# Will this change to a Trainium2 kernel pass its check?

The kernel runs 3 model parts in a row (pe, gru, lumina) on the 8 cores of one Trainium2 chip. It is written with Tile and Bass and kept as a source tree under src/, which a build step joins into one file. The check builds it, runs it in the instruction-level simulator with the race detector on, and compares the outputs with a reference. The source before the change passes.

## The change

~~~diff
--- a/src/common/consts.py
+++ b/src/common/consts.py
@@ -2,10 +2,10 @@
 from src.common.arena import BF, F32
 ALU = mybir.AluOpType
 AX = mybir.AxisListType
-MATS = ("ident", "rot", "head_mean", "pick0", "pick1")
+MATS = ("ident", "rot", "head_mean")
 FOLDS = ("mix2", "mix4")
 PLAN = {
-    "cst": ("D", 0, (128, 5, 128), BF),
+    "cst": ("D", 0, (128, 3, 128), BF),
     "ident32": ("D", 1280, (128, 128), F32),
     "gmix": ("D", 1792, (128, 2, 128), F32),
     "mhalf": ("D", 2816, (128, 16), F32),
@@ -37,12 +37,6 @@
         nc.vector.tensor_scalar(self.rot[:, 0::2], i32[:, 1::2], -1.0, None, ALU.mult)
     def sums(self, nc):
         i32, v = self.ident32, nc.vector
-        for pick in (self.pick0, self.pick1):
-            v.memset(pick[:, 0:32], 0.0)
-        with nc.allow_low_precision("sums of one 1 and zeros"):
-            by16 = i32[:, :].rearrange("p (j m) -> p m j", j=8)
-            for pick, at in ((self.pick0, 0), (self.pick1, 16)):
-                v.tensor_reduce(out=pick[:, at : at + 16], in_=by16, axis=AX.X, op=ALU.add)
         for mix, n in ((self.mix2, 2), (self.mix4, 4)):
             w = 128 // n
             v.tensor_reduce(out=mix[:, 0:w], in_=i32[:, :].rearrange("p (j m) -> p m j", j=n), axis=AX.X, op=ALU.add)
--- a/src/common/exchange.py
+++ b/src/common/exchange.py
@@ -13,21 +13,20 @@
         body()
         n = cc.remote_dma_broadcast_einops(recv, send, remote_sem=cc.sems[0], repeat=pattern)
         return cc.wait_inc(cc.sems[0], n, acquire=[recv], block_collective=hold)
-def publish(tc, sends, wholes, stream="outputs", body=nothing):
-    with tc.collective(replica_groups=ALL, shared_outs=wholes, sems=1, stream=stream) as cc:
-        body()
-        n = 0
-        for recv, send, pattern, sizes in sends:
-            n += cc.remote_dma_broadcast_einops(recv, send, remote_sem=cc.sems[0], repeat=pattern, sizes=sizes)
-        cc.wait_inc(cc.sems[0], n, acquire=wholes)
 class Wire:
     def __init__(self, tc, name):
-        self.name = name
+        self.name, self.n = name, 0
         self.came, self.left = (tc.alloc_semaphore(f"{name}_{x}") for x in ("came", "left"))
-    def send(self, tc, recv, send, **pattern):
-        with tc.tile_critical(name=f"send_{self.name}", done={(self.left, 16): [recv, send]}):
-            tc.nc.gpsimd.remote_dma_broadcast_einops(recv, send, remote_sem=self.came, local_sem=self.left, **pattern)
+    def put(self, nc, recv, send, **pattern):
+        nc.gpsimd.remote_dma_broadcast_einops(recv, send, remote_sem=self.came, local_sem=self.left, **pattern)
+        self.n += 16
+    def send(self, tc, *pairs, **pattern):
+        done = {}
+        with tc.tile_critical(name=f"send_{self.name}", done=done):
+            for recv, send in pairs:
+                self.put(tc.nc, recv, send, **pattern)
+            done[(self.left, self.n)] = list({x.tensor.name: x.tensor.ap() for pair in pairs for x in pair}.values())
     def need(self, *engines):
         for engine in engines:
-            engine.wait_ge(self.came, 16)
+            engine.wait_ge(self.came, self.n)
 
--- a/src/lumina/load.py
+++ b/src/lumina/load.py
@@ -1,3 +1,4 @@
+from concourse import bass
 from src.common import rope
 from src.lumina import config as c
 def cond(nc, t, ins, stream):
@@ -21,7 +22,11 @@
     k["lcs"] = [x for j, name in enumerate(("lumina_cos", "lumina_sin")) for x in rope.load(stream, sp, ins[name], t["lcs"], j, ((0, 2),))]
     return k
 def mlp_down(nc, t, ins, stream):
-    return {"lw_down": [stream.load(nc.sync, t["lw_down"][:, :, :], ins["lumina_w_down"].rearrange("(c p) n -> p c n", p=128))]}
+    w = ins["lumina_w_down"].rearrange("(c p) n -> p c n", p=128)
+    return {"lw_down": [stream.load(nc.sync, t["lw_down"][:, 16 * i : 16 * i + 16, :], w[:, 16 * i : 16 * i + 16, :]) for i in range(2)]}
+def own_mod5(nc, t, every, pid):
+    flat = every.rearrange("r o f -> (r o f)")[5 * c.D : 6 * c.D].unsqueeze(0)
+    nc.sync.dma_start(out=t["lm5row"][:, :], in_=flat[:, bass.ds(pid * 192, 192)])
 def gate_up(nc, t, ins, stream, i):
     name, m = ("gate", "up")[i % 2], i // 2
     w = ins["lumina_w_" + name].rearrange("(c p) n -> p c n", p=128)
@@ -33,6 +38,6 @@
         return [stream.load(nc.sync, t["lw_oa"][:, four, :], w[0:128, four, :])]
     return [stream.load(nc.sync, t["lw_ob"][64 * odd : 64 * odd + 64, :, :], w[128:192, odd::2, :]) for odd in range(2)]
 def rows(nc, t, every, stream):
-    flat = every.rearrange("r o f -> (r o f)")[2 * c.D : 6 * c.D]
-    return {"mod_rows": [stream.load(nc.sync, t["lmods"][:, :, :], flat.rearrange("(j g f) -> g j f", j=4, g=4))]}
+    flat = every.rearrange("r o f -> (r o f)")[2 * c.D : 5 * c.D]
+    return {"mod_rows": [stream.load(nc.sync, t["lmods"][:, 0:3, :], flat.rearrange("(j g f) -> g j f", j=3, g=4))]}
 
--- a/src/lumina/mlp.py
+++ b/src/lumina/mlp.py
@@ -1,52 +1,50 @@
 from concourse import mybir
+from src.common.exchange import Wire
 from src.lumina import config as c
 AF = mybir.ActivationFunctionType
 ALU = mybir.AluOpType
-BLOCKS = range(3)
-def hidden(nc, a, t, s, stream, tk, k, first=0):
+PIECES = range(4)
+def wires(tc):
+    return [Wire(tc, f"hid{j}") for j in PIECES]
+def hidden(nc, a, t, s, stream, tk, k):
     if k == 0:
         for ticket in tk["lw_gu"]:
             stream.need(nc.tensor, ticket)
     u, m = k // 4, k % 4
-    s.sg.wait(nc.tensor, k - first - 1)
-    s.hd.wait(nc.tensor, k - first - 1)
+    s.sg.wait(nc.tensor, k - 1)
+    s.hd.wait(nc.tensor, k - 1)
     for i, name in enumerate(("lw_gate", "lw_up")):
         out = a.bank(2 * (k % 2) + i, 128).rearrange("p (s i) -> p s i", s=8)
         for ch in range(c.K):
             last = nc.tensor.matmul(out, lhsT=t[name][:, ch, 128 * m : 128 * m + 128], rhs=t["lh2_all"][:, :, ch, 16 * u : 16 * u + 16], start=ch == 0, stop=ch == c.K - 1)
         s.pg.up(last)
-def part(t, name, k):
-    return t[name][:, k % 4, 128 * (k // 4) : 128 * (k // 4) + 128]
-def silu(nc, a, t, s, k, first=0):
-    s.pg.wait(nc.scalar, 2 * (k - first) + 1)
-    s.sg.up(nc.scalar.activation(part(t, "lsg", k), a.bank(2 * (k % 2), 128), AF.Silu))
-def multiply(nc, a, t, s, k, first=0):
-    s.sg.wait(nc.vector, k - first + 1)
-    s.pg.wait(nc.vector, 2 * (k - first) + 2)
-    s.hd.up(nc.vector.tensor_tensor(out=part(t, "lhid", k), in0=a.bank(2 * (k % 2) + 1, 128), in1=part(t, "lsg", k), op=ALU.mult))
-def down(nc, a, t, s, stream, tk, u, n, ms=range(4)):
+def gate(t, k):
+    return t["lsg"][:, k % 4, 128 * (k // 4) : 128 * (k // 4) + 128]
+def silu(nc, a, t, s, k):
+    s.pg.wait(nc.scalar, 2 * k + 1)
+    s.sg.up(nc.scalar.activation(gate(t, k), a.bank(2 * (k % 2), 128), AF.Silu))
+def multiply(nc, a, t, s, k):
+    s.sg.wait(nc.vector, k + 1)
+    s.pg.wait(nc.vector, 2 * k + 2)
+    out = t["lhid"][:, k // 2, 128 * (k % 2) : 128 * (k % 2) + 128]
+    s.hd.up(nc.vector.tensor_tensor(out=out, in0=a.bank(2 * (k % 2) + 1, 128), in1=gate(t, k), op=ALU.mult))
+def send(nc, t, s, wire, j):
+    s.hd.wait(nc.gpsimd, 2 * j + 2)
+    wire.put(nc, t["lhid_all"][:, j, :, :], t["lhid"][:, j, :], repeat="R p f -> S p R f")
+def down(nc, a, t, s, stream, tk, wire, j):
     for ticket in tk["lw_down"]:
         stream.need(nc.tensor, ticket)
-    for m in ms:
-        if u == 0:
-            s.hd.wait(nc.tensor, m + 1)
-        last = nc.tensor.matmul(a.bank(4 + n), lhsT=part(t, "lhid", 4 * u + m), rhs=t["lw_down"][:, m, 512 * n : 512 * n + 512], start=m == 0, stop=m == 3)
-    if m == 3:
-        s.pd.up(last)
-def store(nc, a, t, s, u, n):
-    eng = nc.vector if n == 1 else nc.scalar
-    s.pd.wait(eng, n + 1)
-    out = t[f"lps{u}"][:, 512 * n : 512 * n + 512]
-    s.sent.up(nc.vector.tensor_copy(out, a.bank(4 + n)) if n == 1 else nc.scalar.copy(out, a.bank(4 + n)))
-def reduce(nc, a, t, k, s, u):
-    pick = (k.pick0, k.pick1)[u]
-    for g in range(4):
-        last = nc.tensor.matmul(a.bank(2 * u, c.W, rows=slice(32 * g, 32 * g + 32)), lhsT=pick[:, 0:32], rhs=t[f"lpr{u}"][:, c.W * g : c.W * g + c.W], start=True, stop=True, skip_group_check=True)
-    s.pr.up(last)
-def finish(nc, a, t, s, u):
+    wire.need(nc.tensor)
+    for r in range(8):
+        for h in range(2):
+            last = nc.tensor.matmul(a.bank(4 + j // 2, 192), lhsT=t["lhid_all"][:, j, r, 128 * h : 128 * h + 128], rhs=t["lw_down"][:, 4 * r + 2 * (j % 2) + h, :],
+                                    start=j % 2 + r + h == 0, stop=j % 2 + r + h == 9)
+    s.pd.up(last)
+def finish(nc, a, t, s, u, x):
     v = nc.vector
-    s.pr.wait(v, 1)
-    s.yt.up(v.tensor_tensor(out=t["lt32"][:, :], in0=a.bank(2 * u, c.W), in1=t["mod5"][:, :], op=ALU.mult))
-    s.yt.wait(v, 1)
-    s.y.up(v.tensor_tensor(out=t[f"ly{u}"][:, :], in0=t["lxm"][:, :], in1=t["lt32"][:, :], op=ALU.add))
+    s.pd.wait(v, s.pd.count())
+    if u == 0:
+        x.need(v)
+    s.yt.wait(v, s.yt.up(v.tensor_tensor(out=t["lyt"][:, :], in0=a.bank(4 + u, 192), in1=t["lm5"][:, :], op=ALU.mult)))
+    s.y.up(v.tensor_tensor(out=t[f"ly{u}"][:, :], in0=t["lx_all"][:, u, :], in1=t["lyt"][:, :], op=ALU.add))
 
--- a/src/lumina/mod.py
+++ b/src/lumina/mod.py
@@ -48,9 +48,13 @@
 def spread_rows(nc, a, t, s, stream, tk, i):
     for ticket in tk["mod_rows"]:
         stream.need(nc.tensor, ticket)
-    s.mr.wait(nc.tensor, i - 2)
-    s.mp.up(nc.tensor.matmul(a.bank(5 + i % 3, c.W), lhsT=t["lgroup"][:, :], rhs=t["lmods"][:, i, :], start=True, stop=True))
+    s.mp.up(nc.tensor.matmul(a.bank(5 + i, c.W), lhsT=t["lgroup"][:, :], rhs=t["lmods"][:, i, :], start=True, stop=True))
 def store_rows(nc, a, t, s, i):
     s.mp.wait(nc.scalar, i + 1)
-    s.mr.up(nc.scalar.copy(t[f"mod{2 + i}"][:, :], a.bank(5 + i % 3, c.W)))
+    s.mr.up(nc.scalar.copy(t[f"mod{2 + i}"][:, :], a.bank(5 + i, c.W)))
+def spread_own(nc, a, t, s):
+    s.m1.wait(nc.tensor, 1)
+    s.mp.up(nc.tensor.matmul(a.bank(4, 192), lhsT=t["lone"][:, :], rhs=t["lm5row"][:, :], start=True, stop=True))
+    s.mp.wait(nc.scalar, s.mp.count())
+    s.mr.up(nc.scalar.copy(t["lm5"][:, :], a.bank(4, 192)))
 
--- a/src/lumina/out.py
+++ b/src/lumina/out.py
@@ -1,9 +1,9 @@
-from src.common import exchange
+from src.common.first import to_first
 from src.lumina import config as c
-HALF = c.D // 2
+HALF, COLS = c.D // 2, c.D // 8
 def send(tc, t, u, body):
-    sends = [(t[f"lout{u}"][:, c.W * g : c.W * g + c.W], t[f"ly{u}"][32 * g + 16 * u : 32 * g + 16 * u + 16, :], "R i f -> S (R i) f", None) for g in range(4)]
-    exchange.publish(tc, sends, [t[f"lout{u}"][:, :]], body=body)
+    out = t[f"lout{u}"]
+    to_first(tc, [(lambda rank: out[:, COLS * rank : COLS * rank + COLS], t[f"ly{u}"][:, :])], [out[:, :]], f"y2_{u}", body)
 def store(nc, t, out, u, here):
     rows = out.rearrange("(n p) d -> p n d", n=2)
     nc.sync.dma_start(out=rows[:, u, 0:HALF], in_=t[f"lout{u}"][:, 0:HALF], cond=here[0])
--- a/src/lumina/plan.py
+++ b/src/lumina/plan.py
@@ -30,13 +30,15 @@
     "lw_ob": ("A", 24576, (128, 4, 1536), BF),
     "lw_gate": ("B", 0, (128, 12, 512), BF),
     "lw_up": ("B", 12288, (128, 12, 512), BF),
-    "lw_down": ("A", 36864, (128, 4, 1536), BF),
+    "lw_down": ("A", 36864, (128, 32, 192), BF),
+    "lxs": ("A", 49152, (32, 8, 192), F32),
+    "lout1": ("A", 55296, (128, 1536), BF),
     "lmods": ("C", 0, (4, 4, 384), F32),
     "lgroup": ("C", 6144, (4, 128), F32),
+    "lone": ("C", 6656, (1, 128), F32),
     "mod2": ("D", 4096, (128, 384), F32),
     "mod3": ("D", 5632, (128, 384), F32),
     "mod4": ("D", 7168, (128, 384), F32),
-    "mod5": ("D", 8704, (128, 384), F32),
     "lt32": ("D", 10240, (128, 384), F32),
     "lxm": ("D", 11776, (128, 384), F32),
     "lh1": ("D", 15872, (128, 192), BF),
@@ -65,13 +67,13 @@
     "lh2_all": ("B", 30720, (128, 8, 12, 32), BF),
     "lsg": ("B", 36864, (128, 4, 256), F32),
     "lhid": ("B", 40960, (128, 4, 256), BF),
-    "lps0": ("B", 43008, (128, 1536), BF),
-    "lps1": ("B", 46080, (128, 1536), BF),
-    "lpr0": ("B", 49152, (128, 1536), BF),
-    "lpr1": ("B", 52224, (128, 1536), BF),
-    "lout0": ("B", 55296, (128, 1536), BF),
-    "lout1": ("B", 58368, (128, 1536), BF),
-    "ly0": ("B", 64512, (128, 384), BF),
-    "ly1": ("B", 62464, (128, 384), BF),
+    "lhid_all": ("B", 44032, (128, 4, 8, 256), BF),
+    "lout0": ("B", 60416, (128, 1536), BF),
+    "ly0": ("B", 63488, (128, 192), BF),
+    "ly1": ("B", 63872, (128, 192), BF),
+    "lyt": ("B", 64256, (128, 192), F32),
+    "lx_all": ("B", 24576, (128, 2, 192), F32),
+    "lm5": ("B", 26112, (128, 192), F32),
+    "lm5row": ("B", 26880, (1, 192), F32),
 }
 
--- a/src/lumina/proj.py
+++ b/src/lumina/proj.py
@@ -24,4 +24,9 @@
     s.xt.wait(v, 1)
     s.xm.up(v.tensor_tensor(out=t["lxm"][:, :], in0=t["gyl"][:, :], in1=t["lt32"][:, :], op=ALU.add))
     s.xm.wait(v, 1)
+def unfold(nc, t, s):
+    s.xm.wait(nc.scalar, 1)
+    s.rp.wait(nc.scalar, 1)
+    for g in range(4):
+        s.xs.up(nc.scalar.copy(t["lxs"][:, 2 * g : 2 * g + 2, :].rearrange("p s f -> p (s f)"), t["lxm"][32 * g : 32 * g + 32, :]))
 
--- a/src/lumina/sections.py
+++ b/src/lumina/sections.py
@@ -11,7 +11,7 @@
         done[(s.fin.sem, s.fin.n)] = []
 def attend(tc, a, t, k, ins, stream, tk, every, rows):
     nc = tc.nc
-    s = Sems(tc, "la", own="sd yp fin", pe="pj pv ms st2 po pe mp", act="q0 lr rs ex ln rc mr", dve="h2 on vs sq qg tt ro gr rs2")
+    s = Sems(tc, "la", own="sd yp fin", pe="pj pv ms st2 po pe mp", act="q0 lr rs ex ln rc mr", dve="h2 on vs sq qg tt ro gr m1 rs2")
     done = {}
     a.used.clear()
     with tc.tile_critical(name="lumina_attention", done=done):
@@ -31,9 +31,8 @@
             attention.weigh(nc, a, t, s, h)
         gru_out.early(nc, a, t, s)
         s.gr.wait(nc.tensor, 1)
-        for i in range(4):
+        for i in range(3):
             mod.spread_rows(nc, a, t, s, stream, tk, i)
-        warm(nc, a, t, 8, 2)
         nc.scalar.preload_act_table_set("natural_log_exp_and_others")
         for j in range(3):
             qkv.add_bias(nc, a, t, s, j)
@@ -42,11 +41,14 @@
         for i in range(2):
             attention.exponentials(nc, a, t, s, i)
         attention.invert(nc, a, t, s)
-        for i in range(4):
+        for i in range(3):
             mod.store_rows(nc, a, t, s, i)
+        mod.spread_own(nc, a, t, s)
+        warm(nc, a, t, 8, 2)
         s.mr.wait(nc.sync, 4)
         tk["lw_gu"] += [load.gate_up(nc, t, ins, stream, i) for i in (2, 3)]
         s.gr.up(nc.vector.tensor_copy(t["lgroup"][:, :].rearrange("k (g m) -> k g m", g=4), k.ident32[0:4, 0:4].unsqueeze(2).broadcast_to([4, 4, 32])))
+        s.m1.up(nc.vector.memset(t["lone"][:, :], 1.0))
         s.on.up(nc.vector.memset(t["lV"][:, :, :], 1.0))
         nc.vector.memset(t["lsend"][0:64, :, 1, :], 0.0)
         s.on.wait(nc.vector, 1)
@@ -63,7 +65,7 @@
         close(nc, a, s, done, "dve act pe", [(s.sd, ["lsend"]), (s.yp, ["gyp"])], [every])
 def project(tc, a, t, k, ins, stream, tk, heads):
     nc = tc.nc
-    s = Sems(tc, "lo", own="ho fin", pe="pj fm ht", act="rl rp", dve="rb m4 xt xm st fi fo hs hr")
+    s = Sems(tc, "lo", own="ho xs fin", pe="pj fm ht", act="rl rp", dve="rb m4 xt xm st fi fo hs hr")
     done = {}
     a.used.clear()
     with tc.tile_critical(name="lumina_projection", done=done):
@@ -80,52 +82,37 @@
         ln.normalize_second(nc, t, s)
         ln.transpose(nc, a, t, k, s, t["lh2"], 4, 3)
         ln.store(nc, a, t, s, t["lh2_own"][:, :, :], 4, 3)
-        warm(nc, a, t, 20)
-        close(nc, a, s, done, "dve pe act", [(s.ho, ["lh2_own"])])
-def first_tile(tc, a, t, k, stream, tk, rows):
+        proj.unfold(nc, t, s)
+        warm(nc, a, t, 12)
+        close(nc, a, s, done, "dve pe act", [(s.ho, ["lh2_own"]), (s.xs, ["lxs"])])
+def first_tile(tc, a, t, k, stream, tk, rows, pieces, x):
     nc = tc.nc
-    s = Sems(tc, "lm", own="sent hd fin", pe="pg pd", act="sg")
+    s = Sems(tc, "lm", own="hd y fin", pe="pg pd", act="sg", dve="yt")
     done = {}
     a.used.clear()
     with tc.tile_critical(name="lumina_mlp_0", done=done):
-        rows.need(nc.tensor, nc.sync)
-        for i in range(5):
+        rows.need(nc.tensor)
+        for i in range(8):
             mlp.hidden(nc, a, t, s, stream, tk, i)
             mlp.silu(nc, a, t, s, i)
             mlp.multiply(nc, a, t, s, i)
-        for n in mlp.BLOCKS:
-            mlp.down(nc, a, t, s, stream, tk, 0, n)
-            mlp.store(nc, a, t, s, 0, n)
-        close(nc, a, s, done, "dve act pe", [(s.sent, ["lps0"]), (s.hd, [0, 1, "lsg", "lhid"])])
-def second_tile(tc, a, t, k, stream, tk):
+        for j in mlp.PIECES:
+            mlp.send(nc, t, s, pieces[j], j)
+        for j in range(2):
+            mlp.down(nc, a, t, s, stream, tk, pieces[j], j)
+        mlp.finish(nc, a, t, s, 0, x)
+        pieces[3].need(nc.sync)
+        for wire in pieces:
+            done[(wire.left, wire.n)] = []
+        close(nc, a, s, done, "dve act pe", [(s.y, ["ly0"])])
+def second_tile(tc, a, t, k, stream, tk, pieces, x):
     nc = tc.nc
-    s = Sems(tc, "ln", own="hd fin", pe="pg", act="sg")
+    s = Sems(tc, "ln", own="y fin", pe="pd", dve="yt")
     done = {}
     a.used.clear()
     with tc.tile_critical(name="lumina_mlp_1", done=done):
-        for i in range(5, 8):
-            mlp.hidden(nc, a, t, s, stream, tk, i, 5)
-            mlp.silu(nc, a, t, s, i, 5)
-            mlp.multiply(nc, a, t, s, i, 5)
-        close(nc, a, s, done, "dve act pe", [(s.hd, [0, 1, "lsg", "lhid"])])
-def second_down(tc, a, t, k, stream, tk):
-    nc = tc.nc
-    s = Sems(tc, "lq", own="sent fin", pe="pd")
-    done = {}
-    a.used.clear()
-    with tc.tile_critical(name="lumina_mlp_2", done=done):
-        for n in mlp.BLOCKS:
-            mlp.down(nc, a, t, s, stream, tk, 1, n)
-            mlp.store(nc, a, t, s, 1, n)
-        warm(nc, a, t, 8)
-        close(nc, a, s, done, "dve act pe", [(s.sent, ["lps1"])])
-def finish(tc, a, t, k, u):
-    nc = tc.nc
-    s = Sems(tc, f"lf{u}", own="y fin", pe="pr", dve="yt")
-    done = {}
-    a.used.clear()
-    with tc.tile_critical(name=f"lumina_sum_{u}", done=done):
-        mlp.reduce(nc, a, t, k, s, u)
-        mlp.finish(nc, a, t, s, u)
-        close(nc, a, s, done, "dve pe", [(s.y, [f"ly{u}"])])
+        for j in range(2, 4):
+            mlp.down(nc, a, t, s, stream, tk, pieces[j], j)
+        mlp.finish(nc, a, t, s, 1, x)
+        close(nc, a, s, done, "dve pe", [(s.y, ["ly1"])])
 
--- a/src/main.py
+++ b/src/main.py
@@ -1,9 +1,9 @@
 from src.schedule import run
 MESH = ("core_a", "core_b", "hbm")
 def input_shard_spec():
-    cols = {n: (None, MESH) for n in ("pe_w_q", "pe_w_k", "pe_w_v", "lumina_w_mod", "lumina_w_q", "lumina_w_k", "lumina_w_v", "lumina_w_gate", "lumina_w_up")}
+    cols = {n: (None, MESH) for n in ("pe_w_q", "pe_w_k", "pe_w_v", "lumina_w_mod", "lumina_w_q", "lumina_w_k", "lumina_w_v", "lumina_w_gate", "lumina_w_up", "lumina_w_down")}
     vecs = {n: (MESH,) for n in ("pe_b_q", "pe_b_k", "pe_b_v", "lumina_b_mod")}
-    return cols | vecs | {"gru_h0": (MESH, None), "lumina_w_down": (MESH, None)}
+    return cols | vecs | {"gru_h0": (MESH, None)}
 def tile_stack_pe_gru_lumina_kernel(tc, ins, outs):
     run(tc, ins, outs)
 
--- a/src/schedule.py
+++ b/src/schedule.py
@@ -8,7 +8,8 @@
 from src.gru import section as gru_section
 from src.gru.plan import PLAN as GRU_PLAN
 from src.lumina import attention_true_max as l_true_max
-from src.lumina import mod, sections
+from src.lumina import load as l_load
+from src.lumina import mlp, mod, sections
 from src.lumina import out as l_out
 from src.lumina.plan import EARLY as LUMINA_EARLY
 from src.lumina.plan import PLAN as LUMINA_PLAN
@@ -30,7 +31,8 @@
     k.sums(nc)
     tc.no_sync_barrier()
     stream = Stream(tc)
-    rows, heads, rows2 = (exchange.Wire(tc, x) for x in ("rows", "heads", "rows2"))
+    rows, heads, rows2, x = (exchange.Wire(tc, n) for n in ("rows", "heads", "rows2", "x"))
+    pieces = mlp.wires(tc)
     def before_mix():
         tk = front.section(tc, a, t, k, ins, stream)
         tc.no_sync_barrier()
@@ -49,35 +51,33 @@
     tc.no_sync_barrier()
     to_first(tc, pe_out.send_g(t, y0_g), [y0_g[:, :]], "y0_g")
     tc.no_sync_barrier()
-    rows.send(tc, t["hn_all"][:, :, :, :], t["hn_own"][:, :, :], repeat="R p q i -> S p R q i")
+    rows.send(tc, (t["hn_all"][:, :, :, :], t["hn_own"][:, :, :]), repeat="R p q i -> S p R q i")
     tc.no_sync_barrier()
     to_first(tc, pe_out.send_e(t, y0_e), [y0_e[:, :]], "y0_e")
     flag = l_true_max.load_flag(nc, t)
     tc.no_sync_barrier()
     sections.arrive(tc, rows)
+    l_load.own_mod5(nc, t, every, pid)
     pe_out.store(nc, y0_g, outs[0], pid == 0)
     tc.no_sync_barrier()
     sections.attend(tc, a, t, k, ins, stream, tk, every, rows)
     l_true_max.again(tc, a, t, k, flag)
     tc.no_sync_barrier()
-    heads.send(tc, t["lrecv"][:, :, :, :], t["lsend"][:, :, :, :], rearrange="R p S n i -> S p R n i")
+    heads.send(tc, (t["lrecv"][:, :, :, :], t["lsend"][:, :, :, :]), rearrange="R p S n i -> S p R n i")
     tc.no_sync_barrier()
     to_first(tc, gru_out.sends(t, y1), [y1[:, :]], "y1")
     tc.no_sync_barrier()
     sections.project(tc, a, t, k, ins, stream, tk, heads)
     tc.no_sync_barrier()
-    rows2.send(tc, t["lh2_all"][:, :, :, :], t["lh2_own"][:, :, :], repeat="R p q i -> S p R q i")
-    sums = lambda u, body: exchange.scatter(tc, [(t[f"lpr{u}"][:, :], t[f"lps{u}"][:, :])], "R (S i) f -> S (R i) f", body)
-    here = pid == 0, pid_act == 0
-    sums(0, lambda: sections.first_tile(tc, a, t, k, stream, tk, rows2))
+    rows2.send(tc, (t["lh2_all"][:, :, :, :], t["lh2_own"][:, :, :]), repeat="R p q i -> S p R q i")
+    x.send(tc, *((t["lx_all"][:, u, :], t["lxs"][16 * u : 16 * u + 16, :, :]) for u in range(2)), rearrange="R j S f -> S (R j) f")
+    tc.no_sync_barrier()
+    l_out.send(tc, t, 0, lambda: sections.first_tile(tc, a, t, k, stream, tk, rows2, pieces, x))
     tc.no_sync_barrier()
     pe_out.store(nc, y0_e, outs[0], pid == 0)
     nc.sync.dma_start(out=outs[1][:, :], in_=y1[:, :], cond=pid == 0, max_dma_last_dim=4096)
     tc.no_sync_barrier()
-    sections.second_tile(tc, a, t, k, stream, tk)
-    l_out.send(tc, t, 0, lambda: sections.finish(tc, a, t, k, 0))
-    sums(1, lambda: sections.second_down(tc, a, t, k, stream, tk))
-    l_out.send(tc, t, 1, lambda: sections.finish(tc, a, t, k, 1))
+    l_out.send(tc, t, 1, lambda: sections.second_tile(tc, a, t, k, stream, tk, pieces, x))
     for u in range(2):
-        l_out.store(nc, t, outs[2], u, here)
+        l_out.store(nc, t, outs[2], u, (pid == 0, pid_act == 0))
 
~~~

## Review

The diff changes the Lumina tile plan and adds lx_all, lm5 and lm5row in region B at 24576 to 27647. Which tiles in src/lumina/plan.py already lie in those bytes, and which share region A from 36864 and region C at 6656?

~~~text
$ cat -n src/lumina/plan.py | sed -n '1,78p'
1	from src.common.arena import BF, F32, I32
2	EARLY = {
3	    "w_mod": ("A", 0, (128, 12, 1152), BF),
4	    "modv": ("D", 14336, (65, 384), F32),
5	    "bmod": ("D", 64512, (65, 384), BF),
6	    "lvrow": ("D", 18688, (12, 128), BF),
7	    "condb": ("D", 18944, (128, 12), BF),
8	    "lwraw": ("C", 0, (128, 3, 12, 192), BF),
9	    "lgrow": ("C", 13824, (3, 128), BF),
10	    "lcs": ("C", 14080, (128, 2, 2, 32), BF),
11	    "lcsdup": ("C", 14336, (128, 2, 2, 128), BF),
12	    "modrow": ("D", 42112, (4, 768), F32),
13	    "cosL": ("C", 15872, (128, 256), BF),
14	    "sinL": ("D", 18944, (128, 256), BF),
15	    "scaleT": ("D", 15392, (128, 12), F32),
16	    "modb": ("D", 15680, (128, 12), BF),
17	    "lbias": ("D", 3904, (128, 16), F32),
18	    "lgv": ("D", 3968, (128, 4), F32),
19	    "lraw": ("D", 4000, (128, 12), F32),
20	    "lmv": ("D", 4064, (128, 4), F32),
21	    "lbv": ("D", 64512, (1, 192), BF),
22	    "lgp": ("D", 64256, (1, 128), BF),
23	    "lgs": ("D", 3008, (1, 4), BF),
24	    "lsb": ("D", 2944, (128, 4), F32),
25	    "lflag": ("D", 2976, (1, 1), I32),
26	    "lwqkv": ("D", 31744, (128, 6, 576), BF),
27	}
28	PLAN = {
29	    "lw_oa": ("A", 0, (128, 8, 1536), BF),
30	    "lw_ob": ("A", 24576, (128, 4, 1536), BF),
31	    "lw_gate": ("B", 0, (128, 12, 512), BF),
32	    "lw_up": ("B", 12288, (128, 12, 512), BF),
33	    "lw_down": ("A", 36864, (128, 4, 1536), BF),
34	    "lmods": ("C", 0, (4, 4, 384), F32),
35	    "lgroup": ("C", 6144, (4, 128), F32),
36	    "mod2": ("D", 4096, (128, 384), F32),
37	    "mod3": ("D", 5632, (128, 384), F32),
38	    "mod4": ("D", 7168, (128, 384), F32),
39	    "mod5": ("D", 8704, (128, 384), F32),
40	    "lt32": ("D", 10240, (128, 384), F32),
41	    "lxm": ("D", 11776, (128, 384), F32),
42	    "lh1": ("D", 15872, (128, 192), BF),
43	    "hn_own": ("D", 27520, (128, 6, 32), BF),
44	    "hn_all": ("D", 22528, (128, 8, 6, 32), BF),
45	    "hn2": ("A", 37248, (128, 6, 256), BF),
46	    "lqg": ("A", 40320, (128, 3, 256), BF),
47	    "lsq": ("A", 41856, (128, 3, 256), BF),
48	    "lq0": ("A", 43392, (128, 3, 256), BF),
49	    "lrs": ("A", 44928, (128, 3, 256), BF),
50	    "ltmp": ("A", 46464, (128, 3, 256), BF),
51	    "lrope": ("A", 48000, (128, 3, 256), BF),
52	    "lk2": ("A", 49536, (64, 256), BF),
53	    "lV": ("A", 50048, (128, 2, 320), BF),
54	    "lP": ("A", 51328, (128, 3, 2, 256), BF),
55	    "lln": ("A", 60416, (128, 768), F32),
56	    "lnmx": ("A", 54400, (128, 4), BF),
57	    "lnmT": ("A", 54432, (128, 256), BF),
58	    "lrc": ("A", 54944, (128, 3, 256), F32),
59	    "lsend": ("A", 58016, (128, 8, 2, 32), BF),
60	    "lrecv": ("B", 43008, (128, 8, 2, 32), BF),
61	    "lrb": ("A", 60064, (128, 4, 32), BF),
62	    "lmodh": ("B", 27648, (128, 384), F32),
63	    "lh2": ("B", 29184, (128, 384), BF),
64	    "lh2_own": ("B", 29952, (128, 12, 32), BF),
65	    "lh2_all": ("B", 30720, (128, 8, 12, 32), BF),
66	    "lsg": ("B", 36864, (128, 4, 256), F32),
67	    "lhid": ("B", 40960, (128, 4, 256), BF),
68	    "lps0": ("B", 43008, (128, 1536), BF),
69	    "lps1": ("B", 46080, (128, 1536), BF),
70	    "lpr0": ("B", 49152, (128, 1536), BF),
71	    "lpr1": ("B", 52224, (128, 1536), BF),
72	    "lout0": ("B", 55296, (128, 1536), BF),
73	    "lout1": ("B", 58368, (128, 1536), BF),
74	    "ly0": ("B", 64512, (128, 384), BF),
75	    "ly1": ("B", 62464, (128, 384), BF),
76	}
~~~

By the diff's offsets lx_all, lm5 and lm5row lie between the end of lw_up (12288 + 12*512*2 = 24576) and lmodh at 27648, and lxs and lout1 over the end of lrope, lk2, lV, lP, lnmx, lnmT, lrc and the start of lsend. The diff also puts spread_own into bank 4. In sections.attend, what stands around it?

~~~text
$ cat -n src/lumina/sections.py | sed -n '1,80p'
1	from src.common.sems import Sems, close
2	from src.common.warm import warm
3	from src.gru import out as gru_out
4	from src.lumina import attention, ln, load, mlp, mod, proj, qkv
5	def arrive(tc, rows):
6	    s = Sems(tc, "lr", own="fin")
7	    done = {}
8	    with tc.tile_critical(name="lumina_rows", done=done):
9	        rows.need(tc.nc.sync)
10	        s.fin.up(tc.nc.sync.drain(fusable=True))
11	        done[(s.fin.sem, s.fin.n)] = []
12	def attend(tc, a, t, k, ins, stream, tk, every, rows):
13	    nc = tc.nc
14	    s = Sems(tc, "la", own="sd yp fin", pe="pj pv ms st2 po pe mp", act="q0 lr rs ex ln rc mr", dve="h2 on vs sq qg tt ro gr rs2")
15	    done = {}
16	    a.used.clear()
17	    with tc.tile_critical(name="lumina_attention", done=done):
18	        tk |= load.rows(nc, t, every, stream)
19	        tk["lw_o"] += load.w_o(nc, t, ins, stream, 2)
20	        tk["lw_gu"].append(load.gate_up(nc, t, ins, stream, 1))
21	        rows.need(nc.tensor)
22	        for j in range(3):
23	            qkv.project(nc, a, t, s, j)
24	        qkv.means_and_turns(nc, a, t, k, s, (0, 1))
25	        qkv.values(nc, a, t, s, 0)
26	        qkv.means_and_turns(nc, a, t, k, s, (2,))
27	        qkv.values(nc, a, t, s, 1)
28	        for h in range(3):
29	            attention.scores(nc, a, t, s, h)
30	        for h in range(3):
31	            attention.weigh(nc, a, t, s, h)
32	        gru_out.early(nc, a, t, s)
33	        s.gr.wait(nc.tensor, 1)
34	        for i in range(4):
35	            mod.spread_rows(nc, a, t, s, stream, tk, i)
36	        warm(nc, a, t, 8, 2)
37	        nc.scalar.preload_act_table_set("natural_log_exp_and_others")
38	        for j in range(3):
39	            qkv.add_bias(nc, a, t, s, j)
40	        qkv.root(nc, a, t, k, s, (0, 1))
41	        qkv.root(nc, a, t, k, s, (2,))
42	        for i in range(2):
43	            attention.exponentials(nc, a, t, s, i)
44	        attention.invert(nc, a, t, s)
45	        for i in range(4):
46	            mod.store_rows(nc, a, t, s, i)
47	        s.mr.wait(nc.sync, 4)
48	        tk["lw_gu"] += [load.gate_up(nc, t, ins, stream, i) for i in (2, 3)]
49	        s.gr.up(nc.vector.tensor_copy(t["lgroup"][:, :].rearrange("k (g m) -> k g m", g=4), k.ident32[0:4, 0:4].unsqueeze(2).broadcast_to([4, 4, 32])))
50	        s.on.up(nc.vector.memset(t["lV"][:, :, :], 1.0))
51	        nc.vector.memset(t["lsend"][0:64, :, 1, :], 0.0)
52	        s.on.wait(nc.vector, 1)
53	        rows.need(nc.vector)
54	        qkv.spread(nc, t, s)
55	        for j in range(3):
56	            qkv.scale_square(nc, t, s, j)
57	        qkv.turn(nc, a, t, s, (0, 1))
58	        qkv.turn(nc, a, t, s, (2,))
59	        for u in range(2):
60	            qkv.store_values(nc, a, t, s, u)
61	        attention.divide(nc, a, t, s)
62	        gru_out.add_early(nc, a, t, s, stream, tk)
63	        close(nc, a, s, done, "dve act pe", [(s.sd, ["lsend"]), (s.yp, ["gyp"])], [every])
64	def project(tc, a, t, k, ins, stream, tk, heads):
65	    nc = tc.nc
66	    s = Sems(tc, "lo", own="ho fin", pe="pj fm ht", act="rl rp", dve="rb m4 xt xm st fi fo hs hr")
67	    done = {}
68	    a.used.clear()
69	    with tc.tile_critical(name="lumina_projection", done=done):
70	        heads.need(nc.vector, nc.tensor)
71	        proj.pair_up(nc, t, s)
72	        s.rb.wait(nc.sync, 1)
73	        tk |= load.mlp_down(nc, t, ins, stream)
74	        proj.project(nc, a, t, s, stream, tk)
75	        proj.add(nc, a, t, s, stream, tk)
76	        ln.stats(nc, t, s, t["lxm"][:, :])
77	        ln.mix(nc, a, t, k, s, 2)
78	        ln.unmix(nc, a, t, s, 2)
79	        ln.rstd(nc, t, k, s)
80	        ln.normalize_second(nc, t, s)
~~~

The plan alone does not show what lies in B, A and C from other sections' plans. Which plan entries of the front, PE and GRU sections, if any, lie in regions B or C, and what does arena.bank do with used banks?

~~~text
$ grep -rnE '\("[BC]", [0-9]+|def bank|used' src
src/pe/front.py:95:    a.used.clear()
src/pe/plan.py:13:    "w_up0": ("B", 0, (128, 8, 2048), BF),
src/pe/plan.py:14:    "w_up1": ("B", 32768, (128, 8, 2048), BF),
src/pe/plan.py:15:    "w_o": ("C", 0, (128, 8, 1024), BF),
src/pe/mlp_section.py:12:    a.used.clear()
src/pe/back.py:10:    a.used.clear()
src/gru/section.py:16:    a.used.clear()
src/gru/plan.py:3:    "w_in": ("B", 0, (128, 6, 2304), BF),
src/gru/plan.py:4:    "w_back": ("B", 27648, (128, 6, 2304), BF),
src/gru/plan.py:5:    "gw_o": ("B", 55296, (128, 6, 768), BF),
src/common/arena.py:10:    def __init__(self, used):
src/common/arena.py:12:        self.used = used
src/common/arena.py:14:        self.used.add(name)
src/common/arena.py:23:        self.used = set()
src/common/arena.py:24:        self.t = Tensors(self.used)
src/common/arena.py:35:    def bank(self, i, cols=BANK, rows=slice(0, 128), at=0):
src/common/arena.py:38:        self.used.add(i // 2)
src/common/arena.py:40:    def bank_bf(self, i, cols=2 * BANK, rows=slice(0, 128), at=0):
src/common/arena.py:49:        names = [n for n in self.used if n not in but]
src/lumina/sections.py:16:    a.used.clear()
src/lumina/sections.py:68:    a.used.clear()
src/lumina/sections.py:89:    a.used.clear()
src/lumina/sections.py:104:    a.used.clear()
src/lumina/sections.py:115:    a.used.clear()
src/lumina/sections.py:126:    a.used.clear()
src/lumina/plan.py:8:    "lwraw": ("C", 0, (128, 3, 12, 192), BF),
src/lumina/plan.py:9:    "lgrow": ("C", 13824, (3, 128), BF),
src/lumina/plan.py:10:    "lcs": ("C", 14080, (128, 2, 2, 32), BF),
src/lumina/plan.py:11:    "lcsdup": ("C", 14336, (128, 2, 2, 128), BF),
src/lumina/plan.py:13:    "cosL": ("C", 15872, (128, 256), BF),
src/lumina/plan.py:31:    "lw_gate": ("B", 0, (128, 12, 512), BF),
src/lumina/plan.py:32:    "lw_up": ("B", 12288, (128, 12, 512), BF),
src/lumina/plan.py:34:    "lmods": ("C", 0, (4, 4, 384), F32),
src/lumina/plan.py:35:    "lgroup": ("C", 6144, (4, 128), F32),
src/lumina/plan.py:60:    "lrecv": ("B", 43008, (128, 8, 2, 32), BF),
src/lumina/plan.py:62:    "lmodh": ("B", 27648, (128, 384), F32),
src/lumina/plan.py:63:    "lh2": ("B", 29184, (128, 384), BF),
src/lumina/plan.py:64:    "lh2_own": ("B", 29952, (128, 12, 32), BF),
src/lumina/plan.py:65:    "lh2_all": ("B", 30720, (128, 8, 12, 32), BF),
src/lumina/plan.py:66:    "lsg": ("B", 36864, (128, 4, 256), F32),
(49 lines in all)
~~~

The grep shows w_in at B 0 with 6*2304*2 = 27648 bytes, so it covers lx_all, lm5 and lm5row; attend has spread_own after attention.invert with bank 4 in the diff. How does src/common/arena.py place tiles and map bank numbers to the pairs kept in used, and does it track overlap?

~~~text
$ cat -n src/common/arena.py | sed -n '1,60p'
1	from concourse import mybir
2	BF = mybir.dt.bfloat16
3	F32 = mybir.dt.float32
4	I32 = mybir.dt.int32
5	SIZE = {BF: 2, F32: 4, I32: 4}
6	REGIONS = {"A": (0, 65536), "B": (65536, 65536), "C": (131072, 16384), "D": (147456, 65344)}
7	TOTAL = 212800
8	BANK = 512
9	class Tensors(dict):
10	    def __init__(self, used):
11	        super().__init__()
12	        self.used = used
13	    def __getitem__(self, name):
14	        self.used.add(name)
15	        return super().__getitem__(name)
16	class Arena:
17	    def __init__(self, nc):
18	        self.nc = nc
19	        base = -(-nc.sbuf_base // 32) * 32
20	        self.slab = nc.alloc_sbuf_tensor("arena_slab", [128, TOTAL], mybir.dt.uint8)
21	        self.base = base
22	        self.pairs = [nc.alloc_psum_tensor(f"banks{2 * i}{2 * i + 1}", [128, 2 * BANK], F32) for i in range(4)]
23	        self.used = set()
24	        self.t = Tensors(self.used)
25	    def place(self, plan):
26	        for name, (region, offset, shape, dtype) in plan.items():
27	            start, room = REGIONS[region]
28	            size = SIZE[dtype]
29	            for n in shape[1:]:
30	                size *= n
31	            assert offset % 32 == 0 and offset + size <= room, (name, offset, size, room)
32	            assert name not in self.t, name
33	            self.t[name] = self.nc.alloc_sbuf_tensor_at(name, list(shape), dtype, offset=self.base + start + offset)
34	        return self.t
35	    def bank(self, i, cols=BANK, rows=slice(0, 128), at=0):
36	        start = BANK * (i % 2) + at
37	        assert start + cols <= 2 * BANK
38	        self.used.add(i // 2)
39	        return self.pairs[i // 2][rows, start : start + cols]
40	    def bank_bf(self, i, cols=2 * BANK, rows=slice(0, 128), at=0):
41	        return self.bank(i, cols // 2, rows, at // 2).bitcast(BF)
42	    def whole(self, *names):
43	        out = []
44	        for n in names:
45	            x = self.pairs[n] if isinstance(n, int) else dict.__getitem__(self.t, n)
46	            out.append(x[tuple(slice(None) for _ in x.shape)])
47	        return out
48	    def touched(self, *but):
49	        names = [n for n in self.used if n not in but]
50	        return self.whole(*sorted(names, key=str))
~~~

Arena answers: tiles get fixed byte offsets, overlap is not resolved there, and bank 4 is the first 512 columns of pair 2. In the diff spread_own writes columns 0 to 191 of bank 4, and the one wait in its own text ahead of that matmul is m1 >= 1 (lone memset). Which banks do scores, weigh, invert and divide in attention use, and which waits guard them?

~~~text
$ cat -n src/lumina/attention.py | sed -n '1,60p'
1	from concourse import mybir
2	from src.common import attend
3	AF = mybir.ActivationFunctionType
4	def heads(t):
5	    r = t["lrope"]
6	    return (r[0:64, 0, :], r[0:64, 1, :]), (r[64:128, 0, :], r[64:128, 1, :]), (r[0:64, 2, :], t["lk2"][:, :])
7	def scores(nc, a, t, s, h):
8	    s.ro.wait(nc.tensor, 1 if h < 2 else 3)
9	    q, keys = heads(t)[h]
10	    for u in range(2):
11	        last = nc.tensor.matmul(a.bank(h, 256, at=256 * u), lhsT=keys[:, 128 * u : 128 * u + 128], rhs=q, start=True, stop=True)
12	    if h:
13	        s.st2.up(last)
14	def exponentials(nc, a, t, s, i):
15	    s.st2.wait(nc.scalar, i + 1)
16	    src, hs = (a.bank(0, 1024), slice(0, 2)) if i == 0 else (a.bank(2), slice(2, 3))
17	    s.ex.up(nc.scalar.activation(t["lP"][:, hs, :, :].rearrange("p h u q -> p (h u q)"), src, AF.Exp, bias=t["lsb"][:, 1:2], scale=t["lsb"][:, 0:1]))
18	def weigh(nc, a, t, s, h):
19	    s.ex.wait(nc.tensor, 1 if h < 2 else 2)
20	    s.vs.wait(nc.tensor, 2)
21	    at = (0, 64, 192)[h]
22	    for u in range(2):
23	        last = nc.tensor.matmul(a.bank(3 + h // 2, 256, at=256 * (h % 2)), lhsT=t["lV"][:, u, at : at + 128], rhs=t["lP"][:, h, u, :], start=u == 0 and h != 1, stop=u == 1, skip_group_check=True)
24	    if h:
25	        s.po.up(last)
26	OUT = ((3, 0, slice(0, 64), slice(64, 128), 0), (3, 256, slice(64, 128), slice(0, 64), 0), (4, 0, slice(64, 128), slice(0, 64), 1))
27	def invert(nc, a, t, s):
28	    for i, hs in enumerate(((0, 1), (2,))):
29	        s.po.wait(nc.scalar, i + 1)
30	        for h in hs:
31	            bank, at, p, sums, slot = OUT[h]
32	            s.ln.up(attend.log_sums(nc, a.bank(bank, 256, rows=sums, at=at), t["lrc"][p, slot, :]))
33	        s.ln.wait(nc.scalar, s.ln.count())
34	        rc = t["lrc"][:, 0, :] if i == 0 else t["lrc"][64:128, 1, :]
35	        s.rc.up(attend.inverse(nc, rc))
36	def divide(nc, a, t, s):
37	    for h, (bank, at, p, _, slot) in enumerate(OUT):
38	        s.rc.wait(nc.vector, 1 if h < 2 else 2)
39	        cut = lambda x: x.rearrange("p (r i) -> p r i", r=8)
40	        s.sd.up(attend.weigh(nc, t["lsend"][p, :, slot, :], cut(a.bank(bank, 256, rows=p, at=at)), cut(t["lrc"][p, slot, :])))
~~~

Lines 11, 23, 26, 32 and 40 answer: weigh h=2 writes bank 4 columns 0 to 255, invert (scalar) reads rows 0 to 63 and divide (vector) rows 64 to 127. The diff's spread_own follows gru_out.early and spread_rows on the tensor queue. Does gru_out.early (sections.py:32) wait on invert or divide, or use bank 4?

~~~text
$ cat -n src/gru/out.py | sed -n '1,60p'
1	from concourse import mybir
2	from src.common.arena import BF
3	from src.gru import config as c
4	ALU = mybir.AluOpType
5	HALVES = ((0, 512, 0), (512, 256, 1))
6	def early(nc, a, t, s):
7	    for at, w, bank in HALVES:
8	        for q in range(c.K):
9	            last = nc.tensor.matmul(a.bank(bank, w, rows=slice(0, 64)), lhsT=t["gst"][:, q, 0:64], rhs=t["gw_o"][:, q, at : at + w], start=q == 0, stop=q == c.K - 1)
10	        s.pe.up(last)
11	def last(nc, a, t, s, stream, tk):
12	    for ticket in tk["gw_o"]:
13	        stream.need(nc.tensor, ticket)
14	    s.r.wait(nc.tensor, c.STEPS)
15	    for q in range(c.K):
16	        s.hm.wait(nc.tensor, 2 * c.STEPS + 1 + q // 3)
17	        for g in range(c.FOLD):
18	            last = nc.tensor.matmul(a.bank(0, c.W, rows=slice(32 * g, 32 * g + 32)), lhsT=t["gst"][:, q, 64:96], rhs=t["gw_o"][:, q, c.W * g : c.W * g + c.W], start=q == 0, stop=q == c.K - 1, skip_group_check=True)
19	    s.pl.up(last)
20	def unfold(nc, a, t, s):
21	    s.yl.wait(nc.tensor, 1)
22	    for half in range(2):
23	        last = nc.tensor.matmul(a.bank(3, c.W, at=c.W * half), lhsT=t["gpick"][:, half, :], rhs=t["gy4"][:, :], start=True, stop=True, skip_group_check=True)
24	    s.pu.up(last)
25	def picks(nc, t, k, s):
26	    for half in range(2):
27	        pick = k.ident.rearrange("p (j b i) -> p j b i", j=2, b=2)[:, :, half, :]
28	        s.se.up(nc.vector.tensor_copy(t["gpick"][:, half, :].rearrange("p (d j i) -> p d j i", d=2, j=2), pick.unsqueeze(1).broadcast_to([128, 2, 2, 32])))
29	def store_unfolded(nc, a, t, s):
30	    s.pu.wait(nc.scalar, 1)
31	    s.yu.up(nc.scalar.copy(t["gyl"][:, :], a.bank(3, 2 * c.W)))
32	def residual(nc, t, s, stream, tk):
33	    v = nc.vector
34	    for ticket in tk["gb4"] + tk["gx4"]:
35	        stream.need(v, ticket)
36	    s.rs.up(v.tensor_tensor(out=t["gx4"][:, :], in0=t["gx4"][:, :], in1=t["gb4"][:, :], op=ALU.add))
37	def add_early(nc, a, t, s, stream, tk):
38	    v = nc.vector
39	    for ticket in tk["gb_o"]:
40	        stream.need(v, ticket)
41	    s.rs2.wait(v, s.rs2.up(v.tensor_tensor(out=t["gyp"][:, :], in0=t["y_g"][0:64, 0:768], in1=t["gb_o"][:, :], op=ALU.add)))
42	    for i, (at, w, bank) in enumerate(HALVES):
43	        s.pe.wait(nc.vector, i + 1)
44	        s.yp.up(nc.vector.tensor_tensor(out=t["gyp"][:, at : at + w], in0=a.bank(bank, w, rows=slice(0, 64)), in1=t["gyp"][:, at : at + w], op=ALU.add))
45	def add_last(nc, a, t, s):
46	    s.pl.wait(nc.vector, 1)
47	    s.rs.wait(nc.vector, 1)
48	    s.yl.up(nc.vector.tensor_tensor(out=t["gy4"][:, :], in0=a.bank(0, c.W), in1=t["gx4"][:, :], op=ALU.add))
49	def buffer(nc):
50	    return nc.dram_tensor("y1_all", [c.STEPS * 128, c.D], BF)
51	def sends(t, buf):
52	    rows = buf[:, :].rearrange("(t r i) f -> r t i f", t=c.STEPS, r=8)
53	    out = [(lambda rank: rows[rank, 0:4], t["gyp"][:, :])]
54	    for g in range(2):
55	        cols = slice(2 * c.W * g, 2 * c.W * g + 2 * c.W)
56	        out.append((lambda rank, cols=cols: rows[rank, 4:6, :, cols], t["gyl"][32 * g : 32 * g + 32, :]))
57	    return out
~~~

Early (lines 6 to 10) answers: banks 0 and 1, and no wait in its lines. Still unread are the semaphores' wait and up, and the waits that the tensor queue takes on semaphores raised by invert or divide (sd, ln, rc) or by store_rows (mr). Which lines in src/lumina have a tensor-engine wait?

~~~text
$ grep -rnE '(wait|need)\(nc\.tensor|wait\(nc\.(sync|gpsimd)|s\.(sd|rc|ln|mr)\.' src/lumina
src/lumina/proj.py:10:        stream.need(nc.tensor, ticket)
src/lumina/proj.py:13:            s.rb.wait(nc.tensor, 1)
src/lumina/sections.py:21:        rows.need(nc.tensor)
src/lumina/sections.py:33:        s.gr.wait(nc.tensor, 1)
src/lumina/sections.py:47:        s.mr.wait(nc.sync, 4)
src/lumina/sections.py:72:        s.rb.wait(nc.sync, 1)
src/lumina/sections.py:91:        rows.need(nc.tensor, nc.sync)
src/lumina/tables.py:10:    s.ld.wait(nc.tensor, 1)
src/lumina/mlp.py:9:            stream.need(nc.tensor, ticket)
src/lumina/mlp.py:11:    s.sg.wait(nc.tensor, k - first - 1)
src/lumina/mlp.py:12:    s.hd.wait(nc.tensor, k - first - 1)
src/lumina/mlp.py:29:        stream.need(nc.tensor, ticket)
src/lumina/mlp.py:32:            s.hd.wait(nc.tensor, m + 1)
src/lumina/bound.py:17:    s.ls.wait(nc.tensor, 1)
src/lumina/mod.py:8:    stream.need(nc.tensor, tk["cond"])
src/lumina/mod.py:15:        stream.need(nc.tensor, tk["w_mod"][ch // 4])
src/lumina/mod.py:21:        stream.need(nc.tensor, tk["b_mod"][n])
src/lumina/mod.py:37:    stream.need(nc.tensor, ticket)
src/lumina/mod.py:50:        stream.need(nc.tensor, ticket)
src/lumina/mod.py:51:    s.mr.wait(nc.tensor, i - 2)
src/lumina/mod.py:55:    s.mr.up(nc.scalar.copy(t[f"mod{2 + i}"][:, :], a.bank(5 + i % 3, c.W)))
src/lumina/fold.py:8:        stream.need(nc.tensor, ticket)
src/lumina/fold.py:14:        stream.need(nc.tensor, ticket)
src/lumina/ln.py:14:    s.fi.wait(nc.tensor, s.fi.count())
src/lumina/ln.py:39:    s.hr.wait(nc.tensor, s.hr.count())
src/lumina/attention.py:8:    s.ro.wait(nc.tensor, 1 if h < 2 else 3)
src/lumina/attention.py:19:    s.ex.wait(nc.tensor, 1 if h < 2 else 2)
src/lumina/attention.py:20:    s.vs.wait(nc.tensor, 2)
src/lumina/attention.py:32:            s.ln.up(attend.log_sums(nc, a.bank(bank, 256, rows=sums, at=at), t["lrc"][p, slot, :]))
src/lumina/attention.py:33:        s.ln.wait(nc.scalar, s.ln.count())
src/lumina/attention.py:35:        s.rc.up(attend.inverse(nc, rc))
src/lumina/attention.py:38:        s.rc.wait(nc.vector, 1 if h < 2 else 2)
src/lumina/attention.py:40:        s.sd.up(attend.weigh(nc, t["lsend"][p, :, slot, :], cut(a.bank(bank, 256, rows=p, at=at)), cut(t["lrc"][p, slot, :])))
src/lumina/qkv.py:15:    s.h2.wait(nc.tensor, 1)
src/lumina/qkv.py:35:    s.sq.wait(nc.tensor, js[-1] + 1)
src/lumina/qkv.py:36:    s.qg.wait(nc.tensor, js[-1] + 1)
~~~

That list answers: in sections.attend's files the one tensor wait on mr is mod.py:51, with i=3 giving mr >= 1 after invert, and the diff removes it; no tensor wait on sd, ln or rc is listed. What do Sems.wait, Sems.up and close do, and could they add a hidden wait?

~~~text
$ cat -n src/common/sems.py | sed -n '1,60p'
1	ENGINES = {"pe": "tensor", "act": "scalar", "dve": "vector", "pool": "gpsimd"}
2	class Sem:
3	    def __init__(self, tc, name):
4	        self.sem = tc.alloc_semaphore(name)
5	        self.n = self.base = 0
6	        self.seen = {}
7	    def rebase(self):
8	        self.base = self.n
9	        return self
10	    def count(self):
11	        return self.n - self.base
12	    def up(self, inst, by=1):
13	        inst.then_inc(self.sem, by)
14	        self.n += by
15	        return self.count()
16	    def wait(self, engine, value):
17	        key = str(engine.engine)
18	        value += self.base
19	        if value > self.base and value > self.seen.get(key, 0):
20	            engine.wait_ge(self.sem, value)
21	            self.seen[key] = value
22	class Sems:
23	    banks = {}
24	    @classmethod
25	    def start(cls):
26	        cls.banks.clear()
27	    def __init__(self, tc, section, own="", **by_engine):
28	        for name in own.split():
29	            setattr(self, name, Sem(tc, f"{section}_{name}"))
30	        for engine, names in by_engine.items():
31	            bank = self.banks.setdefault(engine, [])
32	            for i, name in enumerate(names.split()):
33	                if i == len(bank):
34	                    bank.append(Sem(tc, f"{engine}_{i}"))
35	                assert not hasattr(self, name), name
36	                setattr(self, name, bank[i].rebase())
37	def close(nc, a, s, done, engines, early=(), dram=(), most=None, late=()):
38	    named = [n for _, names in early for n in names]
39	    for sem, names in early:
40	        done[(sem.sem, sem.n)] = a.whole(*names)
41	    if most:
42	        done[(most.sem, most.n)] = a.touched(*named, *late)
43	    for e in engines.split():
44	        s.fin.up(getattr(nc, ENGINES[e]).drain(fusable=True))
45	    done[(s.fin.sem, s.fin.n)] = (a.whole(*late) if most else a.touched(*named)) + list(dram)
~~~

Lines 12 to 21 of sems.py show that up and wait are plain. Another open point is the outcome of two unordered accesses to one PSUM bank. Where in lib/concourse does the race detector report a read and a write of PSUM that nothing orders?

~~~text
$ grep -rnE '[Rr]ace.?[Dd]etect|[Dd]ata race|RaceCondition|race condition' lib/concourse
(library or docs, not printed)
~~~

Lines 12 to 21 of sems.py answer: up increments, wait emits at most one wait_ge (none for a value at or below the base or already seen by that engine), and these lines order nothing else. The grep pointed to lib/concourse/race_detector.pyi, RaceCondition at line 41, PsumBankConflict at 44 and RaceDetector at 112. Does it compare PSUM accesses across engines by happens-before, and does it split rows or columns of a bank?

~~~text
$ cat -n lib/concourse/race_detector.pyi | sed -n '1,80p'
(library or docs, not printed)
~~~

PsumBankConflict covers two engines on one bank within a 32-partition quadrant that nothing orders, reads included, and the bytes need not be shared. Open are the order of lm5row's load over w_in's bytes and of x and the pieces over B. In src/schedule.py, which sections and barriers stand before arrive, before attend and around rows2.send?

~~~text
$ cat -n src/schedule.py | sed -n '24,84p'
24	    a.place(LUMINA_EARLY)
25	    a.place(GRU_PLAN)
26	    a.place(LUMINA_PLAN)
27	    nc.vector.memset(t["ones"][:, :], 1.0)
28	    nc.vector.memset(t["V"][:, :, 64:128], 1.0)
29	    k.early(nc)
30	    k.sums(nc)
31	    tc.no_sync_barrier()
32	    stream = Stream(tc)
33	    rows, heads, rows2 = (exchange.Wire(tc, x) for x in ("rows", "heads", "rows2"))
34	    def before_mix():
35	        tk = front.section(tc, a, t, k, ins, stream)
36	        tc.no_sync_barrier()
37	        load.own_rows(nc, t, ins)
38	        pid = nc.sync.partition_id()
39	        tc.no_sync_barrier()
40	        attention_true_max.again(tc, a, t, k)
41	        return tk, (pid, nc.scalar.partition_id())
42	    tk, (pid, pid_act) = exchange.scatter(tc, [(t["recv"][:, :, :], t["send"][:, :, :])], body=before_mix)
43	    back.section(tc, a, t, k, ins, stream, tk)
44	    every = mod.gather(tc, t)
45	    mlp_section.section(tc, a, t, k, ins, stream, tk, every)
46	    tc.no_sync_barrier()
47	    (y0_g, y0_e), y1 = pe_out.buffers(nc), gru_out.buffer(nc)
48	    gru_section.section(tc, a, t, k, ins, stream, tk)
49	    tc.no_sync_barrier()
50	    to_first(tc, pe_out.send_g(t, y0_g), [y0_g[:, :]], "y0_g")
51	    tc.no_sync_barrier()
52	    rows.send(tc, t["hn_all"][:, :, :, :], t["hn_own"][:, :, :], repeat="R p q i -> S p R q i")
53	    tc.no_sync_barrier()
54	    to_first(tc, pe_out.send_e(t, y0_e), [y0_e[:, :]], "y0_e")
55	    flag = l_true_max.load_flag(nc, t)
56	    tc.no_sync_barrier()
57	    sections.arrive(tc, rows)
58	    pe_out.store(nc, y0_g, outs[0], pid == 0)
59	    tc.no_sync_barrier()
60	    sections.attend(tc, a, t, k, ins, stream, tk, every, rows)
61	    l_true_max.again(tc, a, t, k, flag)
62	    tc.no_sync_barrier()
63	    heads.send(tc, t["lrecv"][:, :, :, :], t["lsend"][:, :, :, :], rearrange="R p S n i -> S p R n i")
64	    tc.no_sync_barrier()
65	    to_first(tc, gru_out.sends(t, y1), [y1[:, :]], "y1")
66	    tc.no_sync_barrier()
67	    sections.project(tc, a, t, k, ins, stream, tk, heads)
68	    tc.no_sync_barrier()
69	    rows2.send(tc, t["lh2_all"][:, :, :, :], t["lh2_own"][:, :, :], repeat="R p q i -> S p R q i")
70	    sums = lambda u, body: exchange.scatter(tc, [(t[f"lpr{u}"][:, :], t[f"lps{u}"][:, :])], "R (S i) f -> S (R i) f", body)
71	    here = pid == 0, pid_act == 0
72	    sums(0, lambda: sections.first_tile(tc, a, t, k, stream, tk, rows2))
73	    tc.no_sync_barrier()
74	    pe_out.store(nc, y0_e, outs[0], pid == 0)
75	    nc.sync.dma_start(out=outs[1][:, :], in_=y1[:, :], cond=pid == 0, max_dma_last_dim=4096)
76	    tc.no_sync_barrier()
77	    sections.second_tile(tc, a, t, k, stream, tk)
78	    l_out.send(tc, t, 0, lambda: sections.finish(tc, a, t, k, 0))
79	    sums(1, lambda: sections.second_down(tc, a, t, k, stream, tk))
80	    l_out.send(tc, t, 1, lambda: sections.finish(tc, a, t, k, 1))
81	    for u in range(2):
82	        l_out.store(nc, t, outs[2], u, here)
~~~

The schedule shows gru_section (48) before arrive (57) and attend (60), yet not how Tile orders lm5row's load over w_in, so that stays open. The deciding gap is bank 4. In src/lumina/mod.py, what else does spread_rows wait on, and what do its neighbours add to the tensor queue?

~~~text
$ cat -n src/lumina/mod.py | sed -n '34,56p'
34	    flat = every.rearrange("r o f -> (r o f)")[0 : 2 * c.D]
35	    return stream.load(nc.sync, t["modrow"][:, :], flat.rearrange("(r f) -> r f", r=4))
36	def columns(nc, a, t, k, s, stream, ticket):
37	    stream.need(nc.tensor, ticket)
38	    chunks = t["modrow"][:, :].rearrange("r (p q) -> r q p", q=c.K1)
39	    for q in range(c.K1):
40	        last = nc.tensor.transpose(a.bank(0, 4, at=4 * q), chunks[:, q, :], k.ident32[0:4, 0:4])
41	    s.mt.up(last)
42	def store_columns(nc, a, t, s):
43	    s.mt.wait(nc.vector, 1)
44	    ps = a.bank(0, 4 * c.K1).rearrange("p (q n h) -> p n h q", q=c.K1, n=2)
45	    cut = lambda x: x.rearrange("p (h q) -> p h q", h=2)
46	    nc.vector.tensor_copy(cut(t["modb"][:, :]), ps[:, 0])
47	    s.mc.up(nc.vector.tensor_scalar(cut(t["scaleT"][:, :]), ps[:, 1], 1.0, None, ALU.add))
48	def spread_rows(nc, a, t, s, stream, tk, i):
49	    for ticket in tk["mod_rows"]:
50	        stream.need(nc.tensor, ticket)
51	    s.mr.wait(nc.tensor, i - 2)
52	    s.mp.up(nc.tensor.matmul(a.bank(5 + i % 3, c.W), lhsT=t["lgroup"][:, :], rhs=t["lmods"][:, i, :], start=True, stop=True))
53	def store_rows(nc, a, t, s, i):
54	    s.mp.wait(nc.scalar, i + 1)
55	    s.mr.up(nc.scalar.copy(t[f"mod{2 + i}"][:, :], a.bank(5 + i % 3, c.W)))
~~~

The mod.py lines answer: spread_rows waits on the mod_rows tickets and, at i=3, on mr >= 1; the change drops that wait. So the bank 4 write has no order against invert and divide. Does the check report that race? Tile's order for lm5row over w_in and peers' lx_all and lhid_all writes were not closed.

## Verdict

1. The change adds spread_own after attention.invert in attend: a tensor matmul into bank 4, columns 0 to 191, copied by scalar to lm5.
2. attention.py:23 puts head 2's result in bank 4, columns 0 to 255. Scalar reads rows 0 to 63 (lines 26, 29 to 32), vector rows 64 to 127 (line 40, after rc >= 2).
3. Before, spread_rows used banks 5, 6, 7 and 5 again (mod.py:52). At i=3 line 51 waited for mr >= 1, raised after invert on the scalar queue. The change drops it.
4. Now the tensor queue after weigh runs gru_out.early (src/gru/out.py:6-10, no wait), gr >= 1, the mod_rows tickets and m1 >= 1. gr and m1 rise from vector instructions ahead of divide. None of these follows invert or divide. Within this tile_critical body text order alone does not order one queue against another, and Sem.wait (sems.py:16-21) adds nothing. The scalar wait on mp protects just the later copy.
5. So the matmul can overwrite bank 4 before scalar or vector has read it. race_detector.pyi:44-49 gives the name PsumBankConflict, a kind of RaceCondition, to accesses by two engines to one bank within one 32-partition quadrant that nothing orders, reads included.
6. Still open: how Tile orders lm5row's load over w_in, and peer writes to lx_all and lhid_all. By plan.py offsets lx_all, lm5 and lm5row fit between lw_up's end (24576) and lmodh (27648). The bank 4 hazard weighs most: data race.

Forecast: data race.

## The check

~~~text
tile_stack_pe_gru_lumina.py: 49 modules, 2283 lines
E   concourse.bass_interp.WorkerRaceCondition: Worker process crashed during simulation: 1 (exit code 1), 2 (exit code 1), 3 (exit code 1), 4 (exit code 1), 5 (exit code 1), 6 (exit code 1), 7 (exit code 1), 8 (exit code 1)
E   Worker 1 raised bass_rust.PsumBankConflict: PSUM bank conflict (core 0): PE WRITE(banks45) and the earlier Activation READ(banks45) both use PSUM bank 4, partitions 0-31, and nothing orders them: the earlier instruction is Activation instruction #161 and engine PE is only synchronized with Activation instructions through #157. Two engines may not access one 2048-byte PSUM bank within the same 32-partition quadrant at the same time, reads included and whether or not their bytes overlap (here partitions 0-63 on Activation and 0-127 on PE): the bank is one single-ported RAM per partition and the hardware does not arbitrate. On trn2 the NEFF runs to completion and NRT reports TRAINIUM_NC_ERROR_TYPE_PSUM_COLLISION (NRT_EXEC_COMPLETED_WITH_ERR, code 1004), a colliding read can return corrupted data and a colliding Activation or DVE write is mostly dropped; measured for every pairing of a PE write, an Activation read or write and a DVE read or write in one block, clean across quadrants and across banks. Order the two with a semaphore wait, or put them on different banks. (neuron-cc's sc
E   Prior Instruction I-4520 : ACT Activation wait:S[pe_4]>=46 out=[dt.float32@timed_kernel/lrc_250_set+49408:[[768, 64], [1, 256]]] in=[dt.float32@banks45_set:[[1024, 64], [1, 256]], 0, 1, 0] func=ActivationFunctionType.Ln  update:S[act_4]++1 layer=timed_kernel
E   Current Instruction I-4530 :  PE Matmult wait:S[DMAHW0_88]>=16 out=[dt.float32@banks45_set:[[1024, 128], [1, 192]]] in=[dt.float32@timed_kernel/lm5row_267_set:[[192, 1], [1, 192]], dt.float32@timed_kernel/lone_228_set:[[128, 1], [1, 128]]] start_tensor_calc=True stop_tensor_calc=True tile_size=(32, 128) tile_position=(0, 0)  update:S[pe_6]++1 layer=timed_kernel
E   Prior READ AP: PhysicalAccessPattern(ap=[[1024, 64], [1, 256]], offset=0, dtype=dt.float32, dynamic_ap_info=None, memref='banks45', memsetref='banks45_set', shape_register=None, bass_ap=None)
E   Current WRITE AP: PhysicalAccessPattern(ap=[[1024, 128], [1, 192]], offset=0, dtype=dt.float32, dynamic_ap_info=None, memref='banks45', memsetref='banks45_set', shape_register=None, bass_ap=None)
E   Prior Instruction Traceback:
E     File "test_sim_stack_pe_gru_lumina.py", line 1161, in test_tile_stack_pe_gru_lumina
E       _rtest()
E     File "test_sim_stack_pe_gru_lumina.py", line 867, in test_tile_stack_pe_gru_lumina
E       _ret = tile_stack_pe_gru_lumina_kernel(tc, ins, outs)
E     File "src/main.py:8, in tile_stack_pe_gru_lumina_kernel
E       schedule__run(tc, ins, outs)
E     File "src/schedule.py:63, in schedule__run
E       lumina_sections__attend(tc, a, t, k, ins, stream, tk, every, rows)
E     File "src/lumina/sections.py:43, in lumina_sections__attend
E       lumina_attention__invert(nc, a, t, s)
E     File "src/lumina/attention.py:32, in lumina_attention__invert
E       s.ln.up(common_attend__log_sums(nc, a.bank(bank, 256, rows=sums, at=at), t["lrc"][p, slot, :]))
E     File "src/common/attend.py:11, in common_attend__log_sums
E       return nc.scalar.activation(out, ps, common_attend__AF.Ln)
E   Current Instruction Traceback:
E     File "test_sim_stack_pe_gru_lumina.py", line 1161, in test_tile_stack_pe_gru_lumina
E       _rtest()
E     File "test_sim_stack_pe_gru_lumina.py", line 867, in test_tile_stack_pe_gru_lumina
E       _ret = tile_stack_pe_gru_lumina_kernel(tc, ins, outs)
E     File "src/main.py:8, in tile_stack_pe_gru_lumina_kernel
E       schedule__run(tc, ins, outs)
E     File "src/schedule.py:63, in schedule__run
E       lumina_sections__attend(tc, a, t, k, ins, stream, tk, every, rows)
E     File "src/lumina/sections.py:46, in lumina_sections__attend
E       lumina_mod__spread_own(nc, a, t, s)
E     File "src/lumina/mod.py:57, in lumina_mod__spread_own
E       s.mp.up(nc.tensor.matmul(a.bank(4, 192), lhsT=t["lone"][:, :], rhs=t["lm5row"][:, :], start=True, stop=True))
E   (The other workers' errors are in this exception's `raised`, and on stderr.)
1 failed
~~~

## Finding the cause

The run reported PE writing banks45 while the Ln read by Activation (attention.py:32) is unordered. A cure can move spread_own to bank 5 behind mr >= 1. Which lines in src/lumina use banks 5 to 7 or warm?

~~~text
$ grep -rnE 'bank(_bf)?\([^)]*|def warm|warm\(' src/lumina
src/lumina/proj.py:17:            last = nc.tensor.matmul(a.bank(0, c.W, rows=slice(32 * g, 32 * g + 32)), lhsT=left, rhs=w[:, c.W * g : c.W * g + c.W], start=i == 0, stop=i == 11, skip_group_check=True)
src/lumina/proj.py:23:    s.xt.up(v.tensor_tensor(out=t["lt32"][:, :], in0=a.bank(0, c.W), in1=t["mod2"][:, :], op=ALU.mult))
src/lumina/sections.py:47:        warm(nc, a, t, 8, 2)
src/lumina/sections.py:86:        warm(nc, a, t, 12)
src/lumina/tables.py:13:            last = rope.transpose(nc, t["lcsdup"], j, n, 2, n, k.ident, a.bank(2, 256, at=256 * j))
src/lumina/tables.py:19:        last = nc.vector.tensor_copy(dst, a.bank(2, 256, at=256 * j).rearrange("p (m s i) -> p s m i", m=2, s=8))
src/lumina/mlp.py:17:        out = a.bank(2 * (k % 2) + i, 128).rearrange("p (s i) -> p s i", s=8)
src/lumina/mlp.py:25:    s.sg.up(nc.scalar.activation(gate(t, k), a.bank(2 * (k % 2), 128), AF.Silu))
src/lumina/mlp.py:30:    s.hd.up(nc.vector.tensor_tensor(out=out, in0=a.bank(2 * (k % 2) + 1, 128), in1=gate(t, k), op=ALU.mult))
src/lumina/mlp.py:40:            last = nc.tensor.matmul(a.bank(4 + j // 2, 192), lhsT=t["lhid_all"][:, j, r, 128 * h : 128 * h + 128], rhs=t["lw_down"][:, 4 * r + 2 * (j % 2) + h, :],
src/lumina/mlp.py:48:    s.yt.wait(v, s.yt.up(v.tensor_tensor(out=t["lyt"][:, :], in0=a.bank(4 + u, 192), in1=t["lm5"][:, :], op=ALU.mult)))
src/lumina/bound.py:18:    s.lp.up(nc.tensor.matmul(a.bank(0, 1, at=120), lhsT=t["ones"][0:1, :], rhs=t["lgs"][:, 2:3], start=True, stop=True))
src/lumina/bound.py:22:    s.lb.wait(v, s.lb.up(v.tensor_copy(sb[:, 2:3], a.bank(0, 1, at=120))))
src/lumina/attention_true_max.py:15:        ps = a.bank(0, 256)
src/lumina/attention_true_max.py:19:        row = a.bank_bf(1, 128, rows=slice(0, 1))
src/lumina/attention_true_max.py:23:        ps = a.bank(2, 256)
src/lumina/attention_true_max.py:30:        nc.tensor.matmul(a.bank(bank, 256, at=at), lhsT=t["lV"][:, u, v : v + 128], rhs=t["lP"][:, h, u, :], start=u == 0, stop=u == 1)
src/lumina/attention_true_max.py:32:    nc.vector.reciprocal(rc, a.bank(bank, 256, rows=sums, at=at))
src/lumina/attention_true_max.py:34:    attend.weigh(nc, t["lsend"][out, :, slot, :], cut(a.bank(bank, 256, rows=out, at=at)), cut(rc))
src/lumina/mod.py:9:    s.qt.up(nc.tensor.transpose(a.bank_bf(6, 12), t["lvrow"][:, :], k.ident[0:12, 0:12]))
src/lumina/mod.py:12:    s.qs.up(nc.scalar.activation(t["condb"][:, :], a.bank_bf(6, 12), AF.Silu))
src/lumina/mod.py:17:            last = nc.tensor.matmul(a.bank(7, c.W, rows=slice(32 * n, 32 * n + 1)), lhsT=t["condb"][:, ch : ch + 1], rhs=t["w_mod"][:, ch, c.W * n : c.W * n + c.W], start=ch == 0, stop=False)
src/lumina/mod.py:22:        last = nc.tensor.matmul(a.bank(7, c.W, rows=row), lhsT=t["ones"][row, 0:1], rhs=t["bmod"][row, :], start=False, stop=True)
src/lumina/mod.py:28:        s.mv.up(nc.scalar.copy(t["modv"][row, :], a.bank(7, c.W, rows=row)))
src/lumina/mod.py:40:        last = nc.tensor.transpose(a.bank(0, 4, at=4 * q), chunks[:, q, :], k.ident32[0:4, 0:4])
src/lumina/mod.py:44:    ps = a.bank(0, 4 * c.K1).rearrange("p (q n h) -> p n h q", q=c.K1, n=2)
src/lumina/mod.py:51:    s.mp.up(nc.tensor.matmul(a.bank(5 + i, c.W), lhsT=t["lgroup"][:, :], rhs=t["lmods"][:, i, :], start=True, stop=True))
src/lumina/mod.py:54:    s.mr.up(nc.scalar.copy(t[f"mod{2 + i}"][:, :], a.bank(5 + i, c.W)))
src/lumina/mod.py:57:    s.mp.up(nc.tensor.matmul(a.bank(4, 192), lhsT=t["lone"][:, :], rhs=t["lm5row"][:, :], start=True, stop=True))
src/lumina/mod.py:59:    s.mr.up(nc.scalar.copy(t["lm5"][:, :], a.bank(4, 192)))
src/lumina/fold.py:9:    s.gt.up(nc.tensor.transpose(a.bank_bf(0, 4, at=160)[:, 0:3], t["lgrow"][:, :], k.ident[0:3, 0:3]))
src/lumina/fold.py:18:            last = nc.tensor.matmul(a.bank(4, 1, rows=slice(p, p + m), at=100 + col), lhsT=weight(t, ch, at, m), rhs=t["modb"][:, ch : ch + 1], start=ch == 0, stop=ch == c.K - 1, skip_group_check=True)
src/lumina/fold.py:20:        last = nc.tensor.matmul(a.bank(4, 192, rows=slice(0, 1), at=256), lhsT=t["modb"][:, ch : ch + 1], rhs=weight(t, ch, 384, 192), start=ch == 0, stop=ch == c.K - 1, skip_group_check=True)
src/lumina/fold.py:24:    nc.vector.tensor_copy(t["lgv"][:, 0:3], a.bank_bf(0, 4, at=160)[:, 0:3])
src/lumina/fold.py:26:    nc.vector.tensor_copy(t["lbias"][:, 0:3], a.bank(4, 3, at=100))
src/lumina/fold.py:27:    return nc.vector.tensor_copy(t["lbv"][:, :], a.bank(4, 192, rows=slice(0, 1), at=256))
src/lumina/ln.py:15:    s.fm.up(norm.fold_mix(nc, a.bank(bank, 2), k.mix4, t["lmv"][:, 0:2]))
src/lumina/ln.py:18:    s.fo.up(nc.vector.tensor_copy(t["lmv"][:, 0:2], a.bank(bank, 2)))
src/lumina/ln.py:42:        last = nc.tensor.transpose(a.bank_bf(bank, w, at=w * j), h[0:w, 128 * j : 128 * j + 128], k.ident[0:w, 0:w])
src/lumina/ln.py:46:    src = a.bank_bf(bank, 96 * groups).rearrange("p (j g i) -> p j g i", j=3, g=groups)
(53 lines in all)
~~~

The listing above prints 40 of the 53 matching lines in src/lumina. The other writer next to spread_own is warm, called with 8 and 2 right after it in sections.py. Which bank does src/common/warm.py write, and does it wait on anything?

~~~text
$ cat -n src/common/warm.py | sed -n '1,20p'
1	def warm(nc, a, t, n, bank=7, times=4):
2	    ones = t["ones"][:, :].unsqueeze(1).broadcast_to([128, times, 128])
3	    for _ in range(n):
4	        nc.tensor.matmul(a.bank(bank, 128 * times).rearrange("p (n c) -> p n c", n=times), lhsT=t["ones"][:, :], rhs=ones, start=True, stop=True)
~~~

warm answers: its fifth argument is the bank, so sections.py:47 writes bank 2 and waits on nothing; the capped list (40 of 53) shows bank 5 used by spread_rows 0, and does not show qkv's lines. Does spread_own in bank 5 behind mr >= 1, the form that the source before the change had at i=3, clear the conflict?

The message names the tensor matmul of spread_own (mod.py:57) writing bank 4 and the earlier Ln of attention.invert on scalar (attention.py:32) reading partitions 0 to 63 of that bank, with nothing ordering them. The change put spread_own in bank 4, where weigh leaves head 2, and gave it m1 >= 1 alone; the run shows the wait for lm5row's DMA too, and neither follows invert. It also dropped the wait on mr that spread_rows had at i=3 (mr >= 1). The vector read in divide (attention.py:40) is just as unordered. Bank 5 behind mr >= 1 should cure both: spread_rows 0 already writes it earlier on the tensor queue, and mr >= 1 says that store_rows 0 has read it.

~~~diff
--- a/src/lumina/mod.py
+++ b/src/lumina/mod.py
@@ -54,7 +54,8 @@
     s.mr.up(nc.scalar.copy(t[f"mod{2 + i}"][:, :], a.bank(5 + i, c.W)))
 def spread_own(nc, a, t, s):
     s.m1.wait(nc.tensor, 1)
-    s.mp.up(nc.tensor.matmul(a.bank(4, 192), lhsT=t["lone"][:, :], rhs=t["lm5row"][:, :], start=True, stop=True))
+    s.mr.wait(nc.tensor, 1)
+    s.mp.up(nc.tensor.matmul(a.bank(5, 192), lhsT=t["lone"][:, :], rhs=t["lm5row"][:, :], start=True, stop=True))
     s.mp.wait(nc.scalar, s.mp.count())
-    s.mr.up(nc.scalar.copy(t["lm5"][:, :], a.bank(4, 192)))
+    s.mr.up(nc.scalar.copy(t["lm5"][:, :], a.bank(5, 192)))
 
~~~

The bank 4 conflict should go away, and the kernel likely passes. The scalar copy for mr >= 1 stands ahead of the wait on mp >= 4, so no cycle is expected. The open points on lm5row, lx_all and lhid_all could still show a fault in the run.

~~~text
tile_stack_pe_gru_lumina.py: 49 modules, 2284 lines
Relative error of output 0 in the simulator: 3.136e-03
Relative error of output 1 in the simulator: 4.383e-03
Relative error of output 2 in the simulator: 4.836e-03
1 passed
~~~

The fix was run again with one part left out at a time (lines of the changed kernel):
- src/lumina/mod.py:57: needed; without it: E   concourse.bass_interp.WorkerRaceCondition: Worker process crashed during simulation: 1 (exit code 1), 2 (exit code 1), 4 (exit code 1), 5 (exit code 1), 6 (exit code 1), 7 (exit code 1), 8 (exit c
- src/lumina/mod.py:59: needed; without it: E   concourse.bass_interp.WorkerRaceCondition: Worker process crashed during simulation: 1 (exit code 1), 2 (exit code 1), 3 (exit code 1), 4 (exit code 1), 5 (exit code 1), 6 (exit code 1), 7 (exit c

## Why

The change adds spread_own in src/lumina/mod.py, whose tensor matmul writes bank 4, where weigh leaves head 2's result. Invert on scalar (attention.py:32) and divide on vector (attention.py:40) read that result. Neither m1 >= 1 nor the DMA wait printed on the matmul puts it behind those reads. The run raised PsumBankConflict, naming the matmul and invert's Ln read; the printed message does not name divide's read. The fix that passed changed the bank to 5 and added mr >= 1 together, so the runs do not separate the two. In these runs, the matmul that no wait placed after an earlier scalar read of its bank failed; in the source before the change and in the version that passed, the matmul reusing bank 5 stood behind mr >= 1, raised by the scalar copy that read it.

Read before the verdict: src/lumina/plan.py:1-78, src/lumina/sections.py:1-80, src/common/arena.py:1-60, src/lumina/attention.py:1-60, src/gru/out.py:1-60, src/common/sems.py:1-60, lib/concourse/race_detector.pyi:1-80, src/schedule.py:24-84, src/lumina/mod.py:34-56.
